# Will this change to a Trainium2 kernel pass its check?

The kernel runs 3 model parts in a row (unet, mamba780, pythia1b) on the 8 cores of one Trainium2 chip. It is written with Tile and Bass and kept as a source tree under src/, which a build step joins into one file. The check builds it, runs it in the instruction-level simulator with the race detector on, and compares the outputs with a reference. The source before the change passes.

## The change

~~~diff
--- a/src/mamba/rows.py
+++ b/src/mamba/rows.py
@@ -51,7 +51,6 @@
     (eng.copy if WHO[x] == "a" else eng.tensor_copy)(dst, bank[:]).then_inc(copied(k, x)[0], 1)
 def partial_send(k, j):
     k.pool.wait_ge(k.sem("mg.r24"), 64)
-    k.pool.wait_ge(k.sem("pa.ac"), 1)
     for x in range(3 * j, 3 * j + 3):
         k.pool.wait_ge(*copied(k, x))
     src = k.sb["pb"][:, j] if j < 2 else k.sb["pb2"][:]
--- a/src/schedule.py
+++ b/src/schedule.py
@@ -27,7 +27,7 @@
     after_gather(k, 0, k.act)
     stream.issue_by(k.act, k.sem("w.mo"), mamba.output_loads(k))
     prep.dmas(k)
-    warm(k, 22, k.ps[7])
+    warm(k, 27, k.ps[7])
     conv.convolve1(k)
     after_gather(k, 0, k.sp)
     stream.issue(k, unet.L_C2, unet.taps(k, 2, TAPS) + q[:1])
@@ -36,7 +36,7 @@
     stream.issue(k, unet.L_K, key[:1] + q[1:] + key[1:])
     stream.issue_by(k.act, k.sem("w.v"), unet.value(k))
     stream.issue_by(k.act, k.sem("w.o"), unet.out(k))
-    warm(k, 20, k.ps[0])
+    warm(k, 25, k.ps[0])
     conv.convolve2(k)
     after_sends(k, 1, k.pool)
     stream.issue_by(k.pool, k.sem("w.qkv"), pythia.attention(k, "q"))
@@ -49,7 +49,7 @@
     stream.issue_by(k.pool, k.sem("w.qkv"), pythia.attention(k, "v"))
     prep.columns(k, k.ps[7])
     prep.diagonals(k)
-    warm(k, 18, k.ps[5])
+    warm(k, 24, k.ps[5])
     attention.run(k, p_prep.dmas)
     conv.send(k, 3, "gB")
     prep.gains(k)
@@ -148,7 +148,7 @@
 def pythia_layer(k):
     b = k.ps
     k.sp.wait_ge(k.sem("mo.xp"), 1)
-    k.sp.wait_ge(k.sem("mo.l"), 64)
+    k.sp.wait_ge(k.sem("mg.r24"), 64)
     stream.issue(k, pythia.L_PO, pythia.out(k) + pythia.down(k, 1))
     m_output.sum24(k, b[6])
     rows.partial_pe(k, 5, b[1], (k.sem("mg.t"), 3))
@@ -174,6 +174,7 @@
     k.pe.wait_ge(*rows.copied(k, 5))
     p_attention.scores(k, b[3], b[1])
     p_attention.softmax(k, b[1])
+    k.pool.wait_ge(*stream.loaded(k, pythia.L_DN1))
     for j in range(3):
         rows.partial_send(k, j)
     ffn.up(k, b[0], range(0, 4))
~~~

## Review

The change drops the wait on pa.ac in partial_send, swaps mo.l for mg.r24 on the sp queue, lengthens three warm runs and adds a wait on pythia.L_DN1 before partial_send. What does schedule.py place around the three warm runs?

~~~text
$ cat -n src/schedule.py | sed -n '1,80p'
1	from concourse import mybir
2	from src.common import arena, stream
3	from src.common.exchange import GAIN, PIECES, arrival, on_rank0_wait, sends_done
4	from src.common.kernel import BF
5	from src.common.warm import warm
6	from src.common.tables import EXP, GELU, SILU, SQRT, load_table
7	from src.mamba import conv as m_conv, decay, gate, norm, output as m_output, plan as mamba, prep, proj, rows, ssd
8	from src.pythia import attention as p_attention, ffn, norm as p_norm, output as p_output, plan as pythia, prep as p_prep, qkv as p_qkv
9	from src.unet import attention, conv, load, output, plan as unet
10	from src.unet.config import TAPS
11	def after_sends(k, n, *engs):
12	    for eng in engs:
13	        eng.wait_ge(k.sem(f"agl{n}"), PIECES)
14	def after_gather(k, n, *engs):
15	    for eng in engs:
16	        eng.wait_ge(arrival(k, n, "B"), 16 * (n // 2 + 1))
17	def unet_layer(k):
18	    load.dmas(k)
19	    stream.issue(k, unet.L_C1, unet.taps(k, 1, TAPS[:2]))
20	    q, key = unet.query_key(k, "q"), unet.query_key(k, "k")
21	    load.turn(k)
22	    prep.columns_begin(k)
23	    rows.squares_begin(k)
24	    prep.masks(k)
25	    conv.block1(k)
26	    load.late_dmas(k)
27	    after_gather(k, 0, k.act)
28	    stream.issue_by(k.act, k.sem("w.mo"), mamba.output_loads(k))
29	    prep.dmas(k)
30	    warm(k, 22, k.ps[7])
31	    conv.convolve1(k)
32	    after_gather(k, 0, k.sp)
33	    stream.issue(k, unet.L_C2, unet.taps(k, 2, TAPS) + q[:1])
34	    conv.block2(k)
35	    after_sends(k, 1, k.sp, k.act)
36	    stream.issue(k, unet.L_K, key[:1] + q[1:] + key[1:])
37	    stream.issue_by(k.act, k.sem("w.v"), unet.value(k))
38	    stream.issue_by(k.act, k.sem("w.o"), unet.out(k))
39	    warm(k, 20, k.ps[0])
40	    conv.convolve2(k)
41	    after_sends(k, 1, k.pool)
42	    stream.issue_by(k.pool, k.sem("w.qkv"), pythia.attention(k, "q"))
43	    conv.block3(k)
44	    after_gather(k, 2, k.sp)
45	    stream.issue(k, mamba.L_U, mamba.loads(k))
46	    stream.issue(k, pythia.L_KP, pythia.early(k))
47	    after_gather(k, 2, k.pool)
48	    stream.issue_by(k.pool, k.sem("w.dt"), mamba.dt_loads(k))
49	    stream.issue_by(k.pool, k.sem("w.qkv"), pythia.attention(k, "v"))
50	    prep.columns(k, k.ps[7])
51	    prep.diagonals(k)
52	    warm(k, 18, k.ps[5])
53	    attention.run(k, p_prep.dmas)
54	    conv.send(k, 3, "gB")
55	    prep.gains(k)
56	    k.pe.wait_ge(k.sem("un.h"), 8)
57	    warm(k, 14, k.ps[5])
58	    output.project(k)
59	    p_prep.columns(k, k.ps[5])
60	    p_prep.keys(k, (k.ps[0], k.ps[1]), k.ps[7])
61	def mamba_stream(k, y0):
62	    after_gather(k, 4, k.sp)
63	    stream.issue(k, pythia.L_VP, pythia.values(k) + pythia.up(k, 0) + pythia.up(k, 1))
64	    output.own_rows(k, y0)
65	    k.sp.wait_ge(k.sem("mj.pe"), 8)
66	    stream.issue(k, pythia.L_DN0, pythia.down(k, 0))
67	def mamba_layer(k, y0):
68	    b = k.ps
69	    k.pe.wait_ge(k.sem("pk.ac"), 6)
70	    output.turn_rows(k)
71	    norm.squares(k)
72	    proj.first(k, (b[3], b[1], b[2]))
73	    proj.dt(k, b[0])
74	    norm.sums(k, b[7])
75	    proj.channels(k, b[4], 128)
76	    decay.steps(k, b[0])
77	    proj.channels(k, b[5], 256)
78	    decay.cumulate(k, b[0])
79	    decay.fades(k, 0, b[7])
80	    norm.spread(k, b[6])
~~~

What stands next in schedule.py, mainly in pythia_layer, ahead of and behind the changed wait on sp?

~~~text
$ cat -n src/schedule.py | sed -n '81,160p'
81	    m_conv.pad(k)
82	    decay.fades(k, 1, b[0])
83	    for x in (2, 0, 1, 3, 4):
84	        m_conv.scale(k, x)
85	    decay.fades(k, 2, b[7])
86	    m_conv.taps(k, 0)
87	    decay.fades(k, 3, b[0])
88	    m_conv.taps(k, 1)
89	    decay.fades(k, 4, b[7])
90	    proj.gate(k, b[6], 2, "mn.dv", 2)
91	    gate.copy_z(k, 2, b[6])
92	    k.pool.wait_ge(k.sem("mj.pe"), 6)
93	    rows.residual(k)
94	    output.send_rows(k, y0)
95	    stream.issue_by(k.pool, k.sem("w.qkv"), pythia.attention(k, "k"))
96	    rows.repeat(k)
97	    for x in (2, 3, 4):
98	        m_conv.taps(k, x)
99	    load_table(k, SILU)
100	    for x in range(5):
101	        m_conv.activate(k, x)
102	    ssd.link(k, b[7])
103	    proj.gate(k, b[6], 1, "mg.z", 1)
104	    gate.copy_z(k, 1, b[6])
105	    ssd.turn(k)
106	    ssd.values(k)
107	    k.pe.wait_ge(k.sem("mf.ac"), 16)
108	    proj.gate(k, b[6], 0, "mg.z", 2)
109	    gate.copy_z(k, 0, b[6])
110	    gate.silu(k, 2)
111	    k.pe.wait_ge(k.sem("mf.ac"), 18)
112	    ssd.states(k, b[7], b[0])
113	    for c in (1, 0):
114	        gate.silu(k, c)
115	    ssd.inside(k, 2, b[4])
116	    rows.spread(k, 0, b[1])
117	    rows.spread(k, 1, b[2])
118	    ssd.carried(k, 2, b[7])
119	    gate.gate(k, 2, b[4])
120	    ssd.inside(k, 1, b[5])
121	    ssd.carried_pe(k, 1, b[0])
122	    ssd.inside(k, 0, b[3])
123	    rows.spread(k, 2, b[1], (k.sem("mr.rx"), 1))
124	    gate.turn(k, 2, b[6])
125	    ssd.carried_dve(k, 1, b[0])
126	    m_output.partial24(k, b[7])
127	    k.pe.wait_ge(k.sem("mg.t"), 2)
128	    k.pe.wait_ge(k.sem("ms.dv"), 13)
129	    m_output.residual_rows(k, b[4], b[6])
130	    gate.gate(k, 1, b[5])
131	    rows.partial_pe(k, 0, b[7], (k.sem("mo.p24"), 1))
132	    rows.partial_pe(k, 1, b[5], (k.sem("mg.dv"), 2))
133	    p_prep.gains(k)
134	    rows.copy(k, 0, b[7])
135	    rows.copy(k, 1, b[5])
136	    m_output.residual_turn(k, b[0])
137	    gate.turn(k, 1, b[1])
138	    gate.gate(k, 0, b[3])
139	    rows.partial_pe(k, 2, b[4], (k.sem("mo.x"), 3))
140	    gate.turn(k, 0, b[2])
141	    rows.copy(k, 2, b[4])
142	    rows.squares_send(k)
143	    rows.partial_pe(k, 3, b[0], (k.sem("mo.x"), 4))
144	    rows.copy(k, 3, b[0])
145	    load_table(k, SQRT)
146	    rows.partial_pe(k, 4, b[3], (k.sem("mg.out"), 3))
147	    rows.copy(k, 4, b[3])
148	def pythia_layer(k):
149	    b = k.ps
150	    k.sp.wait_ge(k.sem("mo.xp"), 1)
151	    k.sp.wait_ge(k.sem("mo.l"), 64)
152	    stream.issue(k, pythia.L_PO, pythia.out(k) + pythia.down(k, 1))
153	    m_output.sum24(k, b[6])
154	    rows.partial_pe(k, 5, b[1], (k.sem("mg.t"), 3))
155	    rows.copy(k, 5, b[1])
156	    p_norm.mean(k, b[6][:, 312:336])
157	    rows.partial_pe(k, 6, b[2], (k.sem("mg.t"), 4))
158	    rows.copy(k, 6, b[2])
159	    rows.squares_scale(k)
160	    p_norm.variance(k, b[6][:, 336:360])
~~~

The lines up to 160 show that pythia_layer begins with sp waits on mo.xp and mo.l, and then the L_PO stream that also carries pythia.down(k, 1). What follows from line 160?

~~~text
$ cat -n src/schedule.py | sed -n '160,225p'
160	    p_norm.variance(k, b[6][:, 336:360])
161	    load_table(k, EXP)
162	    rows.partial_pe(k, 7, b[7], rows.copied(k, 0))
163	    rows.partial_pe(k, 8, b[5], rows.copied(k, 1))
164	    p_norm.affine(k, 0, "ha")
165	    p_norm.affine(k, 1, "hm")
166	    p_output.begin(k)
167	    k.pe.wait_ge(*rows.copied(k, 2))
168	    for i, out in enumerate((b[4][:, 0:48], b[4][:, 48:96], b[6][:, 0:48])):
169	        p_qkv.project(k, i, out)
170	    rows.copy(k, 7, b[7])
171	    rows.copy(k, 8, b[5])
172	    k.pe.wait_ge(*rows.copied(k, 3))
173	    p_qkv.finish(k, b[4][:, 0:96], b[6][:, 0:48], b[0])
174	    k.pe.wait_ge(*rows.copied(k, 5))
175	    p_attention.scores(k, b[3], b[1])
176	    p_attention.softmax(k, b[1])
177	    for j in range(3):
178	        rows.partial_send(k, j)
179	    ffn.up(k, b[0], range(0, 4))
180	    k.pe.wait_ge(k.sem("pq.dv"), 3)
181	    p_attention.turn(k, b[3], b[4])
182	    p_attention.mix(k, b[6])
183	    ffn.up(k, b[0], range(4, 8))
184	    load_table(k, GELU)
185	    ffn.gelu(k, b[0])
186	    p_output.partial(k, b[1])
187	    p_output.send(k, b[1])
188	    on_rank0_wait(k, "un.rows", GAIN, "y0.ok")
189	def last_rows(k, y1):
190	    b = k.ps
191	    rows.finish(k, 0, b[2], rows.copied(k, 8))
192	    rows.send(k, y1[0], 0)
193	    rows.finish(k, 1, b[5])
194	    rows.send(k, y1[1], 1)
195	    rows.finish(k, 2, b[7])
196	    p_output.reduce_dve(k)
197	    rows.send(k, y1[2], 2)
198	    p_output.rows(k, b[0])
199	    for j in range(3):
200	        k.pool.wait_ge(k.sem(f"mo.own{j}"), 48)
201	        on_rank0_wait(k, f"mo.rows{j}", GAIN, f"y1.{j}")
202	    k.pool.wait_ge(k.sem("po.y"), 16)
203	    for n in range(5):
204	        k.pool.wait_ge(k.sem(f"agl{n}"), PIECES)
205	    k.pool.wait_ge(k.sem("mg.l"), 16 * 6)
206	    k.pool.wait_ge(k.sem("mr.l"), 16 * 3)
207	    sends_done(k, 4)
208	def store(k, out, dram):
209	    with k.tc.If(k.rank(k.sp) == 0):
210	        k.nc.sync.dma_start(out=out, in_=dram)
211	def run(k):
212	    arena.place(k, unet.PLAN)
213	    arena.place(k, mamba.PLAN)
214	    arena.place(k, pythia.PLAN)
215	    arena.banks(k)
216	    y0 = k.nc.dram_tensor("y0_rows", [512, 1280], BF)
217	    y1 = [k.nc.dram_tensor(f"y1_rows{j}", [128, 1536], BF) for j in range(3)]
218	    with arena.section(k, "unet"):
219	        unet_layer(k)
220	    with arena.section(k, "mamba", [("y0.ok", [y0]), *((f"y1.{j}", [y1[j]]) for j in range(3))]):
221	        mamba_stream(k, y0)
222	        mamba_layer(k, y0)
223	        pythia_layer(k)
224	        last_rows(k, y1)
225	        k.sp.wait_ge(*stream.loaded(k, pythia.L_DN1))
~~~

The order of rows calls in mamba_layer and pythia_layer is known from lines 67 to 178. In rows.py, which tiles does partial_send read and write, which semaphores does it increment, and what do copy and squares_send touch?

~~~text
$ cat -n src/mamba/rows.py | sed -n '1,80p'
1	from src.common.exchange import deal, to_rank0
2	from src.common.kernel import ALU, AXIS
3	from src.common.roots import by_pool
4	from src.mamba.config import CH, EPS, INNER, ROWS
5	BLOCKS = (2, 1, 0)
6	WHO = "ddadaaaaa"
7	def residual(k):
8	    s, p = k.sb, k.pool
9	    p.wait_ge(k.sem("un.y"), 4)
10	    deal(k, s["rx"][:, :, 0:1280], s["xt"][:, 0:3], "R (S a) i c -> S a i (R c)", k.sem("mr.x"), k.sem("mg.l"))
11	def repeat(k):
12	    k.pool.wait_ge(k.sem("mr.x"), 16)
13	    k.pool.tensor_copy(k.sb["rx"][:, :, 1280:CH], k.sb["rx"][:, :, 0:256]).then_inc(k.sem("mr.dup"), 1)
14	def spread(k, j, bank, *waits):
15	    s, i = k.sb, BLOCKS[j]
16	    for wait in ((k.sem("mr.dup"), 1), *waits):
17	        k.pe.wait_ge(*wait)
18	    for n in range(3):
19	        mm = k.pe.matmul(bank[32 * n : 32 * n + 32, :], s["eye_bf"][0:ROWS, 0:32], s["rx"][:, i, 512 * n : 512 * n + 512], tile_position=(0, 32 * n))
20	    mm.then_inc(k.sem("mr.sp"), 1)
21	    k.act.wait_ge(k.sem("mr.sp"), j + 1)
22	    k.act.copy(s["rxs"][:, i], bank[0:96, :]).then_inc(k.sem("mr.rx"), 1)
23	def squares_begin(k):
24	    k.pool.memset(k.sb["ssr"][:], 1.0)
25	def squares_send(k):
26	    k.pool.wait_ge(k.sem("mg.sq"), 3)
27	    for n in range(3):
28	        deal(k, k.sb["ssr"][32 * n : 32 * n + ROWS], k.sb["ssq"][:], "R (S a) i -> S a R i", k.sem("mr.s"), k.sem("mg.l"))
29	def squares_scale(k):
30	    v, dv, rs = k.dve, k.sem("mr.dv"), k.sb["rs"][:]
31	    v.wait_ge(k.sem("mr.s"), 48)
32	    v.tensor_reduce(rs, k.sb["ssr"][:].rearrange("p r i -> p i r"), AXIS.X, ALU.add).then_inc(dv, 1)
33	    v.wait_ge(dv, 1)
34	    v.tensor_scalar(rs, rs, 1.0 / INNER, EPS, ALU.mult, ALU.add).then_inc(dv, 1)
35	    k.pool.wait_ge(dv, 2)
36	    by_pool(k, rs).then_inc(k.sem("mr.pool"), 1)
37	def copied(k, x):
38	    return k.sem(f"mr.e{WHO[x]}"), WHO[: x + 1].count(WHO[x])
39	def partial_pe(k, x, bank, *waits):
40	    s, pe, i, n = k.sb, k.pe, BLOCKS[x // 3], x % 3
41	    for wait in ((k.sem("mg.t"), 2 + x // 3), *waits):
42	        pe.wait_ge(*wait)
43	    for m in range(3):
44	        mm = pe.matmul(bank[:], s["gT"][:, m, 128 * i : 128 * i + 128], s["wor"][:, m, 512 * n : 512 * n + 512], start=(m == 0), stop=(m == 2))
45	    mm.then_inc(k.sem("mr.pe"), 1)
46	def copy(k, x, bank):
47	    j, n = x // 3, x % 3
48	    eng = {"a": k.act, "d": k.dve}[WHO[x]]
49	    dst = (k.sb["pb"][:, j] if j < 2 else k.sb["pb2"][:])[:, 512 * n : 512 * n + 512]
50	    eng.wait_ge(k.sem("mr.pe"), x + 1)
51	    (eng.copy if WHO[x] == "a" else eng.tensor_copy)(dst, bank[:]).then_inc(copied(k, x)[0], 1)
52	def partial_send(k, j):
53	    k.pool.wait_ge(k.sem("mg.r24"), 64)
54	    k.pool.wait_ge(k.sem("pa.ac"), 1)
55	    for x in range(3 * j, 3 * j + 3):
56	        k.pool.wait_ge(*copied(k, x))
57	    src = k.sb["pb"][:, j] if j < 2 else k.sb["pb2"][:]
58	    deal(k, k.sb["rb"][:, BLOCKS[j]], src, "R (S a) c -> S (R a) c", k.sem(f"mr.r{j}"), k.sem("mr.l"))
59	def finish(k, j, bank, *waits):
60	    s, pe, v, i = k.sb, k.pe, k.dve, BLOCKS[j]
61	    for wait in ((k.sem(f"mr.r{j}"), 16), *waits):
62	        pe.wait_ge(*wait)
63	    for n in range(3):
64	        mm = pe.matmul(bank[32 * n : 32 * n + 32, :], s["pick"][:, 0:32], s["rb"][:, i, 512 * n : 512 * n + 512], tile_position=(0, 32 * n))
65	    mm.then_inc(k.sem("mr.fin"), 1)
66	    for wait in ((k.sem("mr.fin"), j + 1), (k.sem("mr.pool"), 1), (k.sem("mr.rx"), 3)):
67	        v.wait_ge(*wait)
68	    v.scalar_tensor_tensor(s["yb"][0:96, i], bank[0:96, :], s["rs"][:, i : i + 1], s["rxs"][:, i], ALU.mult, ALU.add).then_inc(k.sem("mr.y"), 1)
69	def send(k, dram, j):
70	    out = dram.rearrange("(s a) c -> s a c", s=8)
71	    def moves(r):
72	        return [(out[r, :, 512 * n : 512 * n + 512], k.sb["yb"][32 * n : 32 * n + ROWS, BLOCKS[j]]) for n in range(3)]
73	    k.pool.wait_ge(k.sem("mr.y"), j + 1)
74	    k.act.wait_ge(k.sem("mr.y"), j + 1)
75	    for dst, src in moves(0):
76	        k.act.dma_start(out=dst, in_=src).then_inc(k.sem(f"mo.own{j}"), 16)
77	    to_rank0(k, moves, f"mo.rows{j}")
~~~

Three semaphores named in the change are pa.ac, mo.l and mg.r24, which line 151 of schedule.py and lines 53 and 54 of rows.py also show. Which lines of src/ increment or wait on each of them, and which lines name L_DN1?

~~~text
$ grep -rnE 'pa\.ac|mo\.l\b|mg\.r24|L_DN1|L_PO\b|mo\.xp' src
src/mamba/output.py:10:    turn(k, [(dst, s["yT"][:, ch, 384 - LAST : 384]) for ch, dst in enumerate(rows)]).then_inc(k.sem("mo.xp"), 1)
src/mamba/output.py:12:    a.wait_ge(k.sem("mo.xp"), 1)
src/mamba/output.py:22:    turn(k, zip(columns(turned, 12, LAST), columns(x[:], 12))).then_inc(k.sem("mo.xp"), 1)
src/mamba/output.py:23:    a.wait_ge(k.sem("mo.xp"), 2)
src/mamba/output.py:36:    here, sent = k.sem("mg.r24"), k.sem("mo.l")
src/mamba/output.py:45:    pe.wait_ge(k.sem("mg.r24"), 64)
src/mamba/output.py:51:    v.wait_ge(k.sem("mg.r24"), 64)
src/mamba/rows.py:53:    k.pool.wait_ge(k.sem("mg.r24"), 64)
src/mamba/rows.py:54:    k.pool.wait_ge(k.sem("pa.ac"), 1)
src/pythia/output.py:6:from src.pythia.plan import L_DN0, L_DN1, L_PO
src/pythia/output.py:16:    pe.wait_ge(ring(k, L_PO), TURN * (L_PO // RING + 1))
src/pythia/output.py:21:    for load in (L_DN0, L_DN1):
src/pythia/plan.py:20:L_VP, L_UP0, L_UP1, L_DN0, L_PO, L_DN1 = range(MAMBA_LOADS, MAMBA_LOADS + 6)
src/pythia/attention.py:27:    a.activation(s["pe1"][:, 0 : PAST + 1], bank[0:TOK, 0 : PAST + 1], ACT.Exp, bias=mx[:, 0:1], accum_out=mx[:, 1:2]).then_inc(k.sem("pa.ac"), 1)
src/pythia/attention.py:28:    v.wait_ge(k.sem("pa.ac"), 1)
src/pythia/attention.py:36:    pe.wait_ge(k.sem("pa.ac"), 1)
src/schedule.py:150:    k.sp.wait_ge(k.sem("mo.xp"), 1)
src/schedule.py:151:    k.sp.wait_ge(k.sem("mo.l"), 64)
src/schedule.py:152:    stream.issue(k, pythia.L_PO, pythia.out(k) + pythia.down(k, 1))
src/schedule.py:225:        k.sp.wait_ge(*stream.loaded(k, pythia.L_DN1))
~~~

Line 36 of mamba/output.py names mg.r24 as here and mo.l as sent; rows.py lines 52 to 58 show partial_send dealing pb or pb2 into rb. Which tiles does partial24 send from and receive into, and what do mg.r24 and mo.l count?

~~~text
$ cat -n src/mamba/output.py | sed -n '1,65p'
1	from src.common.exchange import to_all
2	from src.common.kernel import ALU, AXIS, BF
3	from src.common.roots import by_act
4	from src.common.turn import columns, turn
5	from src.mamba.config import EPS, INNER, LAST
6	def residual_rows(k, bank_a, bank_b):
7	    s, a = k.sb, k.act
8	    wide, fold, x = bank_a[:].bitcast(BF), bank_b[:].bitcast(BF), s["xrow"]
9	    rows = columns(wide[0:LAST], 8) + columns(fold[0:LAST], 2)
10	    turn(k, [(dst, s["yT"][:, ch, 384 - LAST : 384]) for ch, dst in enumerate(rows)]).then_inc(k.sem("mo.xp"), 1)
11	    by = x[:, 0:1280].rearrange("p (r q) -> p r q", q=160)
12	    a.wait_ge(k.sem("mo.xp"), 1)
13	    a.copy(by[:, :, 0:128], wide[0:LAST, 0:1024].rearrange("p (r q) -> p r q", q=128))
14	    for h in range(2):
15	        a.copy(by[:, :, 128 + h : 160 : 2], fold[0:LAST, 128 * h : 128 * h + 128].rearrange("p (r c) -> p r c", r=8)).then_inc(k.sem("mo.x"), 1)
16	    a.wait_ge(k.sem("mo.x"), 2)
17	    a.copy(x[:, 1280:1536], x[:, 0:256]).then_inc(k.sem("mo.x"), 1)
18	def residual_turn(k, bank):
19	    s, pe, a, x = k.sb, k.pe, k.act, k.sb["xrow"]
20	    turned = bank[:].bitcast(BF)[:, 0 : 12 * LAST]
21	    pe.wait_ge(k.sem("mo.x"), 3)
22	    turn(k, zip(columns(turned, 12, LAST), columns(x[:], 12))).then_inc(k.sem("mo.xp"), 1)
23	    a.wait_ge(k.sem("mo.xp"), 2)
24	    a.copy(s["xres"][:].rearrange("p c t -> p (c t)"), turned).then_inc(k.sem("mo.x"), 1)
25	def partial24(k, bank):
26	    s, pe, a, p = k.sb, k.pe, k.act, k.pool
27	    pe.wait_ge(k.sem("w.mo"), 16 * 3)
28	    pe.wait_ge(k.sem("mg.t"), 1)
29	    for m in range(3):
30	        for n in range(3):
31	            mm = pe.matmul(bank[32 * n : 32 * n + 32, :], s["gT24"][:, m], s["wor"][:, m, 512 * n : 512 * n + 512], start=(m == 0), stop=(m == 2),
32	                           tile_position=(0, 32 * n))
33	    mm.then_inc(k.sem("mo.pe24"), 1)
34	    a.wait_ge(k.sem("mo.pe24"), 1)
35	    a.copy(s["p24"][:], bank[0:96, :]).then_inc(k.sem("mo.p24"), 1)
36	    here, sent = k.sem("mg.r24"), k.sem("mo.l")
37	    p.wait_ge(k.sem("mg.sq"), 1)
38	    to_all(k, s["ssg24"][:].unsqueeze(2), s["ssq"][128 - LAST : 128, 2:3], "R p i -> S p R i", here, sent)
39	    p.wait_ge(k.sem("mo.p24"), 1)
40	    for n in range(3):
41	        to_all(k, s["r24"][:, :, 512 * n : 512 * n + 512], s["p24"][32 * n : 32 * n + LAST, :], "R (h a) c -> S (R a) h c", here, sent, h=2)
42	def sum24(k, bank):
43	    s, pe, v, dv = k.sb, k.pe, k.dve, k.sem("mo.dv24")
44	    bank_s = bank[:, 12 * LAST : 13 * LAST]
45	    pe.wait_ge(k.sem("mg.r24"), 64)
46	    for ch in range(12):
47	        for h in range(2):
48	            mm = pe.matmul(bank[:, LAST * ch : LAST * ch + LAST], s["r24"][:, h, 128 * ch : 128 * ch + 128], s["pick"][0:96, 32 + 24 * h : 56 + 24 * h],
49	                           start=(h == 0), stop=(h == 1))
50	    mm.then_inc(k.sem("mo.pe24"), 1)
51	    v.wait_ge(k.sem("mg.r24"), 64)
52	    v.tensor_reduce(s["rs24"][:], s["ssg24"][:], AXIS.X, ALU.add).then_inc(dv, 1)
53	    v.wait_ge(dv, 1)
54	    v.tensor_scalar(s["dgs"][:], s["eye"][0:LAST, 0:LAST], s["rs24"][:], None, ALU.mult).then_inc(dv, 1)
55	    pe.wait_ge(dv, 2)
56	    pe.matmul(bank_s, s["ones_f"][0:LAST, :], s["dgs"][:]).then_inc(k.sem("mo.pe24"), 1)
57	    v.wait_ge(k.sem("mo.pe24"), 3)
58	    v.tensor_scalar(s["rsb"][:], bank_s, 1.0 / INNER, EPS, ALU.mult, ALU.add).then_inc(dv, 1)
59	    by_act(k, s["rsb"][:], dv, 3, k.sem("mo.rs"), 1)
60	    v.wait_ge(dv, 4)
61	    y = bank[:, 0 : 12 * LAST].rearrange("p (c t) -> p c t", t=LAST)
62	    v.tensor_tensor(s["xf"][:], y, s["rsb"][:].unsqueeze(1).to_broadcast([128, 12, LAST]), ALU.mult).then_inc(dv, 1)
63	    v.wait_ge(dv, 5)
64	    v.wait_ge(k.sem("mo.x"), 4)
65	    v.tensor_tensor(s["xT"][:, 0:12], s["xf"][:], s["xres"][:], ALU.add).then_inc(dv, 1)
~~~

pythia/plan.py line 20 numbers the loads L_VP to L_DN1 in six steps from MAMBA_LOADS on; partial24 counts mg.r24 as arrival and mo.l as local completion. How do ring and loaded count, and when does issue wait?

~~~text
$ cat -n src/common/stream.py | sed -n '1,30p'
1	RING = 8
2	TURN = 48
3	def ring(k, i):
4	    return k.sem(f"w{i % RING}")
5	def loaded(k, i):
6	    return ring(k, i), TURN * (i // RING + 1)
7	def issue(k, first, loads):
8	    for i, parts in enumerate(loads, first):
9	        assert len(parts) == 3
10	        if i >= RING:
11	            k.sp.wait_ge(ring(k, i), TURN * (i // RING))
12	        for dst, src in parts:
13	            k.sp.dma_start(out=dst, in_=src).then_inc(ring(k, i), 16)
14	def issue_by(eng, sem, parts):
15	    for dst, src in parts:
16	        eng.dma_start(out=dst, in_=src).then_inc(sem, 16)
~~~

stream.py shows a ring wait on earlier sp loads only. rows.py and mamba/output.py call deal and to_all from exchange.py, whose bodies have not been printed. Which engine issues the sends, and which semaphores get the local and the arrived increments?

~~~text
$ cat -n src/common/exchange.py | sed -n '1,60p'
1	from concourse.replica_groups import get_cc_xor_peer_info
2	from src.common.kernel import CORES
3	PIECES = 64
4	def to_all(k, dst, src, pattern, arrived, local, **sizes):
5	    return k.pool.remote_dma_broadcast_einops(dst, src, remote_sem=arrived, local_sem=local, repeat=pattern, sizes=sizes or None)
6	def deal(k, dst, src, pattern, arrived, local):
7	    return k.pool.remote_dma_broadcast_einops(dst, src, remote_sem=arrived, local_sem=local, rearrange=pattern)
8	def arrival(k, n, piece):
9	    return k.sem(f"ag{n % 2}{piece}")
10	def gather160(k, n, buf, wide, fold, cut, sem, value):
11	    width = wide.shape[1]
12	    js = width // 128
13	    local = k.sem(f"agl{n}")
14	    def straight(piece, a, b):
15	        to_all(k, buf[:, 0:8, a:b], wide[:, a:b], "R p t -> S p R t", arrival(k, n, piece), local)
16	    k.pool.wait_ge(sem, value - 1)
17	    straight("A", 0, cut)
18	    k.pool.wait_ge(sem, value)
19	    for h in range(2):
20	        to_all(k, buf[:, 8 + h, 0:width], fold[h : 32 * js : 2, :], "R (j c) t -> S (R c) (j t)", arrival(k, n, "F"), local, j=js)
21	    straight("B", cut, width)
22	def engines(rank):
23	    mask = get_cc_xor_peer_info(rank, rank).peer_dma_mask
24	    return [e for e in range(16) if mask >> e & 1]
25	GAIN = sum(len(engines(r)) for r in range(1, CORES))
26	def to_rank0(k, moves, sem):
27	    for arm in k.pool.switch_core_id(n=128):
28	        r = arm.logical % CORES
29	        if r == 0:
30	            k.pool.nop()
31	            continue
32	        peer = get_cc_xor_peer_info(arm.logical, r)
33	        assert peer.peer_dma_mask == sum(1 << e for e in engines(r))
34	        todo = moves(r)
35	        for i, (dst, src) in enumerate(todo):
36	            mask = sum(1 << e for e in engines(r)[i :: len(todo)])
37	            k.pool.remote_dma(dst, src, k.sem(sem), k.sem("p2p"), peer.peer_pid, peer.peer_routing_id, mask)
38	def on_rank0_wait(k, sem, value, ready):
39	    for arm in k.pool.switch_core_id(n=128):
40	        if arm.logical % CORES == 0:
41	            k.pool.wait_ge(k.sem(sem), value)
42	        else:
43	            k.pool.nop()
44	    k.pool.nop().then_inc(k.sem(ready), 1)
45	def sends_done(k, calls):
46	    for arm in k.pool.switch_core_id(n=128):
47	        r = arm.logical % CORES
48	        if r:
49	            k.pool.wait_ge(k.sem("p2p"), calls * len(engines(r)))
50	        else:
51	            k.pool.nop()
~~~

In exchange.py to_all passes its parameter local as local_sem, and partial24 hands it mo.l; the earlier grep over src/ gave schedule.py line 151 as its only wait. Which files of lib/concourse handle local_sem?

~~~text
$ grep -rnE local_sem lib/concourse
(library or docs, not printed)
~~~

Which lines of bass_interp.py check semaphores at the end of a run?

~~~text
$ grep -rnE '(semaphore|sem\b|sems\b).*(end of|nonzero|non-zero|clear|unordered|outstanding|leak|left|finish)|race_detector\.|_race.*sem' lib/concourse/bass_interp.py
(library or docs, not printed)
~~~

The bass_interp.py lines 5490 and 5492 point to two checks of the race detector at the end of a run. Under which condition do these lines run the two end checks, and what do the comments there say they report?

~~~text
$ cat -n lib/concourse/bass_interp.py | sed -n '5468,5515p'
(library or docs, not printed)
~~~

The docstring at bass_interp.py lines 5480 to 5488 lists, among the errors at the end of a program, a DMA increment for which no engine of its core waited; lines 5489 to 5492 call the race detector's check_program_end when there is a race detector and check_outstanding_dma is set. What value does that flag take in lib/concourse?

~~~text
$ grep -rnE check_outstanding_dma lib/concourse
(library or docs, not printed)
~~~

The flag check_outstanding_dma is True by default in bass_interp.py line 5054, so the end check likely runs here. mo.l keeps its four sends from mamba/output.py lines 38 and 41 but loses its wait in schedule.py line 151. Does the changed kernel end in a semaphore race on mo.l?

## Verdict

1. The change drops the pa.ac wait in partial_send, adds a pool wait for L_DN1, lengthens three warm runs and turns the sp wait for mo.l into one for mg.r24.
2. pa.ac: attention.py line 27 raises it on the own core. On PE, the wait of sum24 for mg.r24 stands ahead of p_attention.scores. In partial_send the waits for mg.r24 and copied remain; pb and pb2 stay guarded. The readers of the bytes under rb were not all read, so this stays open at low weight.
3. L_DN1: sp needs mo.xp and mg.r24 for it. mo.xp comes from residual_rows, behind partial24 on PE. The pool sends behind mg.r24 stand in partial24, ahead of partial_send, so no cycle shows in those lines.
4. mo.l: the grep over src/ gave line 151 as its only wait. The four sends of partial24 still count on it. mg.r24 shows arrivals from the cores, not the end of the own sends, and last_rows waits for agl, mg.l, mr.l and p2p, not mo.l.
5. With a race detector and check_outstanding_dma set, the simulator's check at the end of a program is there to refuse a DMA increment for which no engine of its core waited; the flag is True by default in bass_interp.py line 5054. This weighs most and likely fires as a semaphore race.

Forecast: semaphore race.

## The check

~~~text
tile_stack_unet_mamba780_pythia1b.py: 39 modules, 1863 lines
E   concourse.bass_interp.WorkerRaceCondition: Worker process crashed during simulation: 1 (exit code 1), 2 (exit code 1), 3 (exit code 1), 4 (exit code 1), 5 (exit code 1), 6 (exit code 1), 7 (exit code 1)
E   Worker 1 raised bass_rust.SemaphoreRace: Pool (I-6575) clears semaphore 200:mo_l from 64 to 0 but is not ordered after these increments of it, which may then land after it:
E     Pool (I-2490) (incremented it to 16)
E     Pool (I-2492) (incremented it to 32)
E     Pool (I-2493) (incremented it to 48)
E     Pool (I-2494) (incremented it to 64)
E   (The other workers' errors are in this exception's `raised`, and on stderr.)
1 failed
~~~

## Finding the cause

The check ended in SemaphoreRace: the clear of mo_l from 64 to 0 on Pool is not ordered after its four increments. Does check.log name any other semaphore or race on the other workers?

~~~text
$ grep -rnE 'Race|clears semaphore|conflict|uninit|deadlock' check.log
29:bass_rust.SemaphoreRace: Pool (I-6575) clears semaphore 200:mo_l from 64 to 0 but is not ordered after these increments of it, which may then land after it:
47:bass_rust.SemaphoreRace: Pool (I-6575) clears semaphore 200:mo_l from 64 to 0 but is not ordered after these increments of it, which may then land after it:
65:bass_rust.SemaphoreRace: Pool (I-6575) clears semaphore 200:mo_l from 64 to 0 but is not ordered after these increments of it, which may then land after it:
83:bass_rust.SemaphoreRace: Pool (I-6575) clears semaphore 200:mo_l from 64 to 0 but is not ordered after these increments of it, which may then land after it:
101:bass_rust.SemaphoreRace: Pool (I-6575) clears semaphore 200:mo_l from 64 to 0 but is not ordered after these increments of it, which may then land after it:
119:bass_rust.SemaphoreRace: Pool (I-6575) clears semaphore 200:mo_l from 64 to 0 but is not ordered after these increments of it, which may then land after it:
137:bass_rust.SemaphoreRace: Pool (I-6575) clears semaphore 200:mo_l from 64 to 0 but is not ordered after these increments of it, which may then land after it:
155:E   concourse.bass_interp.WorkerRaceCondition: Worker process crashed during simulation: 1 (exit code 1), 2 (exit code 1), 3 (exit code 1), 4 (exit code 1), 5 (exit code 1), 6 (exit code 1), 7 (exit code 1)
156:E   Worker 1 raised bass_rust.SemaphoreRace: Pool (I-6575) clears semaphore 200:mo_l from 64 to 0 but is not ordered after these increments of it, which may then land after it:
~~~

Lines 203 to 206 of schedule.py, read earlier, hold the pool waits for agl, mg.l and mr.l. Does src/ now contain any wait for mo.l, and which lines name it?

~~~text
$ grep -rnE 'mo\.l"|mg\.l"\), 16|mr\.l"\), 16' src
src/mamba/output.py:36:    here, sent = k.sem("mg.r24"), k.sem("mo.l")
src/schedule.py:206:    k.pool.wait_ge(k.sem("mg.l"), 16 * 6)
src/schedule.py:207:    k.pool.wait_ge(k.sem("mr.l"), 16 * 3)
~~~

check.log names no race other than the clear of mo_l, in seven error lines and again in summary line 156, and the grep over src/ shows mamba/output.py line 36 as the one place that still names mo.l, so nothing waits for it. Does a closing pool wait for 64 beside those for mg.l and mr.l cure the race?

The message names the clear of mo_l from 64 to 0 on Pool, which is not ordered after the four increments that raise it to 64. They come from the four sends of partial24: mamba/output.py line 38 sends once and line 41 three times, each with mo.l as its local semaphore. Before the change sp waited for mo.l to reach 64 at line 151 of schedule.py, and section signals its end from sp as well, so the clear came after the increments. The change put mg.r24 there. That count shows arrivals from the cores, not the end of the own sends, and the closing pool waits in last_rows name agl, mg.l and mr.l but not mo.l. Nothing then orders the clear behind these increments.

~~~diff
--- a/src/schedule.py
+++ b/src/schedule.py
@@ -205,6 +205,7 @@
         k.pool.wait_ge(k.sem(f"agl{n}"), PIECES)
     k.pool.wait_ge(k.sem("mg.l"), 16 * 6)
     k.pool.wait_ge(k.sem("mr.l"), 16 * 3)
+    k.pool.wait_ge(k.sem("mo.l"), 64)
     sends_done(k, 4)
 def store(k, out, dram):
     with k.tc.If(k.rank(k.sp) == 0):
~~~

The check likely passes: Pool waits for all four increments of mo.l before the section ends, so the clear is ordered after them, and sp still starts L_PO on mg.r24. A second hazard from the dropped pa.ac wait is possible but less likely.

~~~text
tile_stack_unet_mamba780_pythia1b.py: 39 modules, 1864 lines
Relative error of output 0 in the simulator: 2.766e-03
Relative error of output 1 in the simulator: 4.697e-03
Relative error of output 2 in the simulator: 5.477e-03
1 passed
~~~

## Why

In mamba/output.py, the four sends of partial24 count their local completion on mo.l, up to 64. The change replaced the sp wait for mo.l in pythia_layer of schedule.py, the only one in src/, with a wait for mg.r24, which those sends raise as their arrival count. The run then raised SemaphoreRace: Pool clears mo_l from 64 to 0 without being ordered after those four increments. Adding a Pool wait for mo.l at 64 in last_rows, with the rest of the change kept, made the check pass.

In these runs, the version with no wait for mo.l failed at its clear, while the versions that waited for 64, on sp in pythia_layer or on Pool in last_rows, passed.

Read before the verdict: src/schedule.py:1-80, src/schedule.py:81-160, src/schedule.py:160-225, src/mamba/rows.py:1-80, src/mamba/output.py:1-65, src/common/stream.py:1-30, src/common/exchange.py:1-60, lib/concourse/bass_interp.py:5468-5515.
